# Will this change to a Trainium2 kernel pass its check?

The kernel runs 3 model parts in a row (ditl, santa, persimmon) on the 8 cores of one Trainium2 chip. It is written with Tile and Bass and kept as a source tree under src/, which a build step joins into one file. The check builds it, runs it in the instruction-level simulator with the race detector on, and compares the outputs with a reference. The source before the change passes.

## The change

~~~diff
--- a/src/ditl/ffn.py
+++ b/src/ditl/ffn.py
@@ -1,14 +1,16 @@
-from src.common import bias
+from src.common import bias, norm
 from src.common.section import section
 from src.common.types import ACT
 from src.ditl import out
 from src.santa import fold
+def hidden(m):
+    return [getattr(m, f"hid{i}") for i in range(4)]
 def up(env, m):
     nc, a = env.nc, env.arena
     with section(env, "a_up") as s:
         freed = []
         for j in range(8):
-            ps, w = a.bank(4 + j % 4), env.stream.get(f"a_up{j}")
+            ps, w, hid = a.bank(4 + j % 4), env.stream.get(f"a_up{j}"), hidden(m)[j // 2]
             if j >= 4:
                 nc.tensor.wait_ge(s.act.sem, freed[j - 4])
             for i in range(4):
@@ -18,25 +20,31 @@
             s.free(s.pe, w)
             for i in range(4):
                 n = 4 * j + i
-                s.act.up(nc.scalar.activation(m.hid[:, n, :], ps[:, i * 128 : (i + 1) * 128], ACT.Gelu_apprx_tanh, bias=m.bmod[:, 48 + n : 49 + n]))
+                s.act.up(nc.scalar.activation(hid[:, n % 8, :], ps[:, i * 128 : (i + 1) * 128], ACT.Gelu_apprx_tanh, bias=m.bmod[:, 48 + n : 49 + n]))
             freed.append(s.act.n)
-        s.free(s.pe, m.h2, *a.banks(4, 5, 6, 7))
-        s.free(s.act, m.hid, m.bmod, *a.banks(4, 5, 6, 7))
+            if j >= 4:
+                s.free(s.act, *a.banks(4 + j % 4))
+            if j % 2:
+                s.free(s.act, hid)
+        s.free(s.pe, m.h2)
+        s.free(s.act, m.bmod)
 def down(env, m):
-    nc, a, c = env.nc, env.arena, env.consts
+    nc, a, c, work = env.nc, env.arena, env.consts, env.santa.work
     fold.weights(env, env.santa)
     with section(env, "a_down", 1) as s:
-        for nb in range(2):
-            bias.start(nc, a.bank(nb), c.ones, m.brow, 1, slice(nb * 512, (nb + 1) * 512))
-        for k in range(32):
-            w = env.stream.get(f"a_down{k // 4}")
-            for nb in range(2):
-                last = nc.tensor.matmul(a.bank(nb), m.hid[:, k, :], w[:, k % 4, nb * 512 : (nb + 1) * 512], start=False, stop=k == 31)
-            if k % 4 == 3:
+        for i, cols in enumerate(out.PARTS):
+            bank = a.bank(i)[:, 0 : cols.stop - cols.start]
+            bias.start(nc, bank, c.ones, m.brow, 1, cols)
+            for k in range(32):
+                w = env.stream.get(f"a_down{k // 4}")
+                last = nc.tensor.matmul(bank, hidden(m)[k // 8][:, k % 8, :], w[:, k % 4, cols], start=False, stop=k == 31)
+                if cols is out.PARTS[-1] and k % 4 == 3:
+                    s.pe.up(last)
+                    s.free(s.pe, w)
+            if cols is not out.PARTS[-1]:
                 s.pe.up(last)
-                s.free(s.pe, w)
-        for nb in range(2):
-            out.residual(env, m, s, m.y, m.x1, nb, a.bank(nb), m.gate1)
-        s.free(s.pe, m.hid, m.brow, c.ones, *a.banks(0, 1))
-        s.free(s.dve, m.tmp, m.x1, m.gate1, m.y, *a.banks(0, 1))
+            out.residual(env, m, s, m.y, m.x1, cols, bank, m.gate1)
+            norm.stats(nc, s, m.y[:, cols], work, i)
+        s.free(s.pe, *hidden(m), m.brow, c.ones)
+        s.free(s.dve, m.tmp, m.x1, m.gate1, m.y, work, *a.banks(0, 2))
 
--- a/src/ditl/layer.py
+++ b/src/ditl/layer.py
@@ -19,6 +19,7 @@
     for name in ("b_mod", "b_up"):
         pack.load(nc.sync, name, env.ins["ditl_" + name])
     bias.load(nc.sync, m.brow, [env.ins[name][:] for name in ("ditl_b_o", "ditl_b_down")])
+    mod.load_gates(env, m)
     return pack
 def attention_half(env):
     nc, tc = env.nc, env.tc
@@ -38,16 +39,15 @@
         qkv.fold(env, m, 1)
         pack.turn(nc, env.arena.bank(7), c.ident)
         pack.out(nc, m.bmod[:], "b_mod", "b_up")
+        consts.build_sums(env)
         warm.up(env, 6, 5)
         qkv.first(env, m)
         attention.early(env, m)
-        consts.build_sums(env)
         qkv.second(env, m)
         env.stream.hold()
         weights.mod(env, 1)
         weights.out(env)
         weights.up(env, range(0, 8))
-        mod.load_gates(env, m)
         attention.run(env, m)
         exchange.gather(cc, 3, m.z1[:], m.part1[:], "R i f -> S R (i f)")
         for g, mix in enumerate((m.mix0, m.mix1)):
--- a/src/ditl/ln.py
+++ b/src/ditl/ln.py
@@ -22,7 +22,7 @@
         s.free(s.pool, m.work, c.minus_half)
 def second(env, m, s, idle):
     nc, c = env.nc, env.consts
-    ready = norm.normalise(nc, s, m.xn[:], norm.chunks(m.x1), m.work, 2, cfg.EPS, c.minus_half, idle=idle)
+    ready = norm.normalise(nc, s, m.xn[:], norm.chunks(m.x1), m.work, 3, cfg.EPS, c.minus_half, idle=idle)
     banks = norm.places(env, 2, 8)
     a, b = norm.turn(nc, s, banks, [m.xn[:, k * 128 : (k + 1) * 128] for k in range(8)], c.ident[:], ready)
     nc.vector.wait_ge(s.pe.sem, a)
--- a/src/ditl/out.py
+++ b/src/ditl/out.py
@@ -2,8 +2,9 @@
 from src.common.section import section
 from src.common.types import ADD, MUL
 from src.ditl import ln
-def residual(env, m, s, out, x, nb, bank, gate):
-    nc, cols = env.nc, slice(nb * 512, nb * 512 + 512)
+PARTS = (slice(0, 512), slice(512, 768), slice(768, 1024))
+def residual(env, m, s, out, x, cols, bank, gate):
+    nc = env.nc
     nc.vector.wait_ge(s.pe.sem, s.pe.n)
     n = s.dve.up(nc.vector.tensor_tensor(out=m.tmp[:, cols], in0=bank, in1=gate[:, cols], op=MUL))
     nc.vector.wait_ge(s.dve.sem, n)
@@ -14,18 +15,18 @@
     nc, a, c = env.nc, env.arena, env.consts
     ws = [env.stream.get(f"a_o{j}") for j in range(2)]
     with section(env, "a_out", 1) as s:
-        for nb in range(2):
-            cols = slice(nb * 512, (nb + 1) * 512)
-            bias.start(nc, a.bank(nb), c.ones, m.brow, 0, cols)
+        for i, cols in enumerate(PARTS):
+            bank = a.bank((0, 1, 6)[i])[:, 0 : cols.stop - cols.start]
+            bias.start(nc, bank, c.ones, m.brow, 0, cols)
             for r in range(8):
-                last = nc.tensor.matmul(a.bank(nb), m.mixes[:, r].rearrange("p g i -> p (g i)"), ws[r // 4][:, r % 4, cols], start=False, stop=r == 7)
+                last = nc.tensor.matmul(bank, m.mixes[:, r].rearrange("p g i -> p (g i)"), ws[r // 4][:, r % 4, cols], start=False, stop=r == 7)
             s.pe.up(last)
-            if nb == 0:
+            if i == 0:
                 env.stream.go(nc.tensor)
-            residual(env, m, s, m.x1, m.x, nb, a.bank(nb), m.gate0)
-            norm.stats(nc, s, m.x1[:, cols], m.work, nb)
-        s.free(s.pe, *ws, m.mixes, m.brow, c.ones, *a.banks(0))
-        s.free(s.dve, m.tmp, m.x, m.x1, m.gate0, m.work, *a.banks(0))
+            residual(env, m, s, m.x1, m.x, cols, bank, m.gate0)
+            norm.stats(nc, s, m.x1[:, cols], m.work, i)
+        s.free(s.pe, *ws, m.mixes, m.brow, c.ones)
+        s.free(s.dve, m.tmp, m.x, m.x1, m.gate0, m.work, *a.banks(0, 6))
 def norm_second(env, m):
     c, a = env.consts, env.arena
     with section(env, "a_ln2", 1) as s:
--- a/src/ditl/plan.py
+++ b/src/ditl/plan.py
@@ -19,7 +19,7 @@
     "pt": ([128, 2, 8, 512], BF16, A + 12 * KB),
     "xs0": ([128, 8, 8, 64], BF16, A + 12 * KB),
     "xs1": ([128, 8, 8, 64], BF16, A + 20 * KB),
-    "hid": ([128, 32, 128], BF16, A + 28 * KB),
+    **{f"hid{i}": ([128, 8, 128], BF16, A + (28 + 2 * i) * KB) for i in range(4)},
     "wf": ([128, 3, 8, 128], BF16, A + 28 * KB),
     "xt": ([128, 2, 8, 64], BF16, A + 34 * KB),
     "sh": ([128, 8], BF16, A + 36 * KB),
--- a/src/santa/attention.py
+++ b/src/santa/attention.py
@@ -1,5 +1,6 @@
 from src.common.section import section
 from src.common.types import ACT, AX, BF16, MAX
+from src.santa import qkv
 ITEMS = [(t, h) for t in (5, 4, 3, 2, 1, 0) for h in (0, 1)]
 N = len(ITEMS)
 class Attention:
@@ -7,11 +8,12 @@
         self.env, self.m, self.s, self.nc, self.c = env, m, s, env.nc, env.consts
         zero = [0] * (N + 5)
         self.maxed, self.weighed, self.turned, self.out, self.mixed, self.normed, self.back, self.last = (list(zero) for _ in range(8))
+        self.rest = qkv.Rest(env, m, s)
     def scores(self, i):
         nc, m, s, c, (t, h) = self.nc, self.m, self.s, self.c, ITEMS[i]
         pair, n = self.env.arena.bank(2 * (i % 2), 2), (t + 1) * 128
         q = m.q[:, h, t * 128 : (t + 1) * 128]
-        nc.tensor.wait_ge(s.act.sem, self.weighed[i - 2])
+        nc.tensor.wait_ge(s.act.sem, max(self.weighed[i - 2], self.rest.queries[h] if t < 3 else 0))
         for lo in range(0, n, 512):
             hi, bank = min(lo + 512, n), pair[:, lo // 512, :]
             last = nc.tensor.matmul(bank[:, : hi - lo], q, m.kt[:, lo:hi], start=True, stop=hi < n)
@@ -37,7 +39,9 @@
     def mix(self, i):
         nc, m, s, t = self.nc, self.m, self.s, ITEMS[i][0]
         bank = self.env.arena.bank(6 + i % 2)[:, 0:128]
-        nc.tensor.wait_ge(s.dve.sem, max(self.out[i], self.last[i - 2]))
+        nc.tensor.wait_ge(s.dve.sem, max(self.out[i], self.last[i - 2], self.rest.values if i == 0 else 0))
+        if i == 1:
+            nc.tensor.wait_ge(s.act.sem, self.rest.queries[0])
         for j in range(t + 1):
             last = nc.tensor.matmul(bank, m.pt[:, i % 2, j * 128 : (j + 1) * 128], m.v[:, j, :], start=j == 0, stop=j == t)
         self.mixed[i] = s.pe.up(last)
@@ -62,8 +66,11 @@
             for step, at in ((a.scores, i), (a.turn, i - 2), (a.mix, i - 3), (a.finish, i - 4)):
                 if 0 <= at < N:
                     step(at)
-        everything = env.arena.banks(*range(8))
-        s.free(s.pe, m.q, m.kt, m.v, m.p, m.pt, m.mixq, c.ident, c.causal_t, *everything)
-        s.free(s.dve, m.nm, m.sums, m.rec, m.pt, *everything)
-        s.free(s.act, m.p, m.nm, m.sums, m.rec, m.mixq, *everything)
+            a.rest.step(i)
+        banks = env.arena.banks
+        s.free(s.pe, m.q, m.kt, m.v, m.p, m.pt, m.mixq, c.ident, c.causal_t)
+        s.free(s.dve, m.v, m.sums, m.rec, m.pt, *banks(6, 7))
+        s.free(s.dve, *banks(4, 5), at=a.out[N - 1])
+        s.free(s.act, m.q, *banks(0, 2), at=a.weighed[N - 1])
+        s.free(s.act, m.p, m.nm, m.sums, m.rec, m.mixq)
 
--- a/src/santa/ffn.py
+++ b/src/santa/ffn.py
@@ -3,7 +3,7 @@
 from src.common.types import ACT, ADD
 from src.santa import config as cfg
 def up(env, m, g, part, bias, hold_pool=False):
-    nc, a, h2s, hid = env.nc, env.arena, (m.h2s0, m.h2s1)[g], (m.hid0, m.hid1)[g]
+    nc, a, h2s, hid = env.nc, env.arena, (m.h2s0, m.h2s1)[g], getattr(m, f"hid{g}{part}")
     ws = [env.stream.get(f"b_up{j}") for j in range(4)]
     with section(env, f"b_up{g}{part}", part % 2) as s:
         groups = Groups(env, s, (4, 5))
@@ -12,13 +12,12 @@
                 for k in range(cfg.KT):
                     last = nc.tensor.matmul(bank[:, 0:384], ws[k // 4][:, k % 4, n * 128 : (n + 1) * 128], h2s[:, :, k, :], start=k == 0, stop=k == cfg.KT - 1)
                 return last
-            out = hid[:, n, :].rearrange("p (t s i) -> p s t i", t=3, s=8)
+            out = hid[:, n % 2, :].rearrange("p (t s i) -> p s t i", t=3, s=8)
             gelu = lambda bank: [nc.scalar.activation(out, bank[:, 0:384].rearrange("p (s t i) -> p s t i", s=8, t=3), ACT.Gelu_apprx_tanh, bias=m.cols[:, bias + n : bias + n + 1])]
             groups.run(matmuls, (nc.scalar, s.act, gelu))
             if hold_pool and n == 0:
                 nc.gpsimd.wait_ge(s.pe.sem, s.pe.n)
                 env.stream.go(nc.tensor)
-            s.free(s.pe, a.psum[4 + n % 2])
             s.free(s.act, a.psum[4 + n % 2])
         if g == 0 and part == 3:
             nc.scalar.preload_act_table(ACT.Exp)
@@ -26,7 +25,7 @@
         s.free(s.pe, h2s, *ws)
         s.free(s.act, hid, m.cols)
 def down(env, m, g, nb):
-    nc, a, hid = env.nc, env.arena, (m.hid0, m.hid1)[g]
+    nc, a, hids = env.nc, env.arena, [getattr(m, f"hid{g}{i}") for i in range(4)]
     part = (m.part0, m.part1, m.part2, m.part0)[nb] if g else (m.part0, m.part1)[nb % 2]
     ws = [env.stream.get(f"b_down{j}") for j in range(4)]
     with section(env, f"b_down{g}{nb}", nb % 2) as s:
@@ -34,13 +33,12 @@
         for t in range(3):
             def matmuls(bank):
                 for k in range(cfg.HID):
-                    last = nc.tensor.matmul(bank, hid[:, k, t * 128 : (t + 1) * 128], ws[k // 2][:, k % 2, nb * 512 : (nb + 1) * 512], start=k == 0, stop=k == cfg.HID - 1)
+                    last = nc.tensor.matmul(bank, hids[k // 2][:, k % 2, t * 128 : (t + 1) * 128], ws[k // 2][:, k % 2, nb * 512 : (nb + 1) * 512], start=k == 0, stop=k == cfg.HID - 1)
                 return last
             groups.run(matmuls, (nc.scalar, s.act, lambda bank: [nc.scalar.copy(part[:, t, :], bank)]))
-            s.free(s.pe, a.psum[groups.banks[t % 2]])
             s.free(s.act, a.psum[groups.banks[t % 2]])
         env.stream.go(nc.tensor)
-        s.free(s.pe, hid, *ws)
+        s.free(s.pe, *hids, *ws)
         s.free(s.act, part)
     return part
 def add_up(env, m, g, nb, which, stats=None):
@@ -58,7 +56,7 @@
             nc.vector.wait_ge(s.dve.sem, n)
             s.dve.up(nc.vector.bn_stats(out=stats[rows, 6 * nb : 6 * nb + 6], in_=y[rows]))
             s.free(s.dve, stats)
-        s.free(s.pe, z, fold, *a.banks(4 + nb % 2))
+        s.free(s.pe, z, fold)
         s.free(s.dve, y, m.x1, *a.banks(4 + nb % 2))
     return y[rows]
 
--- a/src/santa/layer.py
+++ b/src/santa/layer.py
@@ -15,15 +15,13 @@
     weights.out(env, range(4))
 def attention_half(env):
     tc, m, x = env.tc, env.santa, env.ditl.y
-    with tc.collective(replica_groups=ALL, shared_outs=[m.xs0[:], m.xs1[:], m.kvs[:], m.mixes[:]], sems=4) as cc:
-        warm.up(env, 6, 7)
+    with tc.collective(replica_groups=ALL, shared_outs=[m.xs0[:], m.xs1[:], m.mixes[:]], sems=3) as cc:
+        warm.up(env, 2, 7)
         ln.first(env, m, x)
+        for slot, (g, xs) in enumerate(((1, m.xs1), (0, m.xs0))):
+            exchange.gather(cc, slot, xs[:], m.xt[:, g], "R p k i -> S p R k i")
         env.pack_b.out(env.nc, m.cols[:], "b_q", "b_m")
         fold.bias_out(env, m)
-        exchange.gather(cc, 0, m.xs1[:], m.xt[:, 1], "R p k i -> S p R k i")
-        qkv.keys_values(env, m)
-        exchange.gather(cc, 2, m.kvs[:], m.kv[:], "R p k t -> S p R k t")
-        exchange.gather(cc, 1, m.xs0[:], m.xt[:, 0], "R p k i -> S p R k i")
         env.stream.hold()
         weights.out(env, range(4, 8))
         weights.up(env, (0, 1))
@@ -32,12 +30,12 @@
         env.stream.hold()
         weights.up(env, (2, 3))
         persimmon_weights.keys(env)
-        warm.up(env, 24, 3)
-        qkv.queries(env, m)
-        qkv.order(env, m)
+        warm.up(env, 14, 3)
+        qkv.later(env, m)
+        qkv.keys(env, m)
         attention.run(env, m)
         for g, mix in ((1, m.mix1), (0, m.mix0)):
-            exchange.scatter(cc, 3, m.mixes[:, :, :, 64 * g : 64 * g + 48], mix[:], "R p h (S i) -> S p R h i", wait=g == 0, acquire=m.mixes[:])
+            exchange.scatter(cc, 2, m.mixes[:, :, :, 64 * g : 64 * g + 48], mix[:], "R p h (S i) -> S p R h i", wait=g == 0, acquire=m.mixes[:])
     warm.up(env, 16, 3)
     at = {name: env.pack_b.at[name][0] for name in env.pack_b.at}
     with tc.collective(replica_groups=ALL, shared_outs=[env.y0_all[:, :, :], m.h2s1[:]], sems=2) as cc:
--- a/src/santa/ln.py
+++ b/src/santa/ln.py
@@ -1,4 +1,4 @@
-from src.common import norm
+from src.common import norm, warm
 from src.common.section import section
 from src.common.types import ACT, ADD, BF16, MUL
 from src.santa import config as cfg
@@ -7,9 +7,7 @@
 def first(env, m, x):
     nc, c, a = env.nc, env.consts, env.arena
     with section(env, "b_ln1") as s:
-        for i in range(2):
-            norm.stats(nc, s, x[:, i * 512 : (i + 1) * 512], m.work, i)
-        ready = norm.normalise(nc, s, m.xn[:], norm.chunks(x), m.work, 2, cfg.EPS, c.minus_half)[-1]
+        ready = norm.normalise(nc, s, m.xn[:], norm.chunks(x), m.work, 3, cfg.EPS, c.minus_half, idle=warm.pace(env, 3))[-1]
         banks = norm.places(env, 0, 8)
         one, two = norm.turn(nc, s, banks, [m.xn[:, k:1024:8] for k in range(8)], c.ident[:], [ready] * 2)
         for i, (eng, up, n, lo, hi, copy) in enumerate(((nc.vector, s.dve, one, 0, 5, nc.vector.tensor_copy), (nc.scalar, s.act, two, 5, 8, nc.scalar.copy))):
@@ -19,11 +17,11 @@
         nc.scalar.preload_act_table(ACT.Exp)
         s.free(s.dve, x, m.xn, m.work, m.xt, c.minus_half, *a.banks(0))
         s.free(s.act, m.xt, *a.banks(0))
-        s.free(s.pe, c.ident, m.xn, *a.banks(0))
+        s.free(s.pe, c.ident, m.xn, c.ones, c.blocks, *a.banks(2))
         s.free(s.pool, m.work, c.minus_half)
-def second(env, m, s, cols):
+def second(env, m, s, cols, idle):
     nc, c, a = env.nc, env.consts, env.arena
-    ready = norm.normalise(nc, s, m.xn2[:], norm.chunks(m.x1), m.work, 4, cfg.EPS, c.minus_half)
+    ready = norm.normalise(nc, s, m.xn2[:], norm.chunks(m.x1), m.work, 5, cfg.EPS, c.minus_half, idle=idle)
     banks = norm.places(env, 0, 16)
     for b, n in enumerate(norm.turn(nc, s, banks, [m.xn2[:, k * 128 : (k + 1) * 128] for k in range(16)], c.ident[:], ready)):
         eng = (nc.vector, nc.scalar)[b % 2]
--- a/src/santa/out.py
+++ b/src/santa/out.py
@@ -1,4 +1,4 @@
-from src.common import bias, norm
+from src.common import bias, norm, warm
 from src.common.section import section
 from src.common.types import ADD
 from src.santa import ln
@@ -7,12 +7,15 @@
     bias.load(env.nc.sync, m.brow, halves)
 def part(nb):
     return slice(nb * 512, (nb + 1) * 512), slice(nb % 2 * 512, (nb % 2 + 1) * 512)
+PARTS = [(nb, slice(0, 512), 4 + nb) for nb in range(3)] + [(3, slice(0, 256), 7), (3, slice(256, 512), 3)]
+def within(whole, cols):
+    return slice(whole.start + cols.start, whole.start + cols.stop)
 def run(env, m, x, cols):
     nc, a, c, added = env.nc, env.arena, env.consts, []
     ws = [env.stream.get(f"b_o{j}") for j in range(8)]
     with section(env, "b_out", 1) as s:
-        for nb in range(4):
-            bank, (wide, half) = a.bank(4 + nb), part(nb)
+        for i, (nb, piece, b) in enumerate(PARTS):
+            bank, (wide, half) = a.bank(b)[:, 0 : piece.stop - piece.start], (within(whole, piece) for whole in part(nb))
             bias.start(nc, bank, c.ones, m.brow, nb // 2, half)
             for k in range(16):
                 last = nc.tensor.matmul(bank, m.mixes[:, k // 2, k % 2, :], ws[k // 2][:, k % 2, wide], start=False, stop=k == 15)
@@ -21,17 +24,17 @@
             nc.vector.wait_ge(s.pe.sem, s.pe.up(last))
             added.append(s.dve.up(nc.vector.tensor_tensor(out=m.x1[:, wide], in0=bank, in1=x[:, half], op=ADD)))
             nc.vector.wait_ge(s.dve.sem, added[-1])
-            norm.stats(nc, s, m.x1[:, wide], m.work, nb)
+            norm.stats(nc, s, m.x1[:, wide], m.work, i)
         s.free(s.pe, *ws, m.mixes)
         s.free(s.dve, x)
         for nb in range(4):
-            nc.tensor.wait_ge(s.dve.sem, added[nb])
+            nc.tensor.wait_ge(s.dve.sem, added[nb + nb // 3])
             last = bias.start(nc, a.bank(4 + nb), c.ones, m.brow, 2 + nb // 2, part(nb)[1], stop=True)
         s.pe.up(last)
-        s.free(s.pe, m.brow, c.ones, *a.banks(4, 5, 6, 7))
-        ln.second(env, m, s, cols)
-        s.free(s.pe, m.xn2, c.ident, *a.banks(0, 2))
-        s.free(s.dve, m.x1, m.xn2, m.work, m.cols, m.h2, *a.banks(0, 2, 4, 5, 6, 7))
+        s.free(s.pe, m.brow, *a.banks(4, 5, 6, 7))
+        ln.second(env, m, s, cols, warm.pace(env, 3))
+        s.free(s.pe, m.xn2, c.ident, c.ones, c.blocks, *a.banks(2))
+        s.free(s.dve, m.x1, m.xn2, m.work, m.cols, m.h2, *a.banks(0, 2))
         s.free(s.act, m.h2, m.cols, *a.banks(0, 2))
         s.free(s.pool, m.work, c.minus_half)
 def add_bias(env, m):
--- a/src/santa/plan.py
+++ b/src/santa/plan.py
@@ -15,15 +15,13 @@
     "xt": ([128, 2, 8, 48], BF16, A + 40 * KB),
     "xs0": ([128, 8, 8, 48], BF16, A + 12 * KB),
     "xs1": ([128, 8, 8, 48], BF16, A + 18 * KB),
-    "kv": ([128, 2, 96], BF16, A + 42 * KB),
-    "kvs": ([128, 8, 2, 96], BF16, A + 24 * KB),
     "q": ([128, 2, 768], BF16, A + 28 * KB),
     "kt": ([128, 768], BF16, A + 31 * KB),
     "vt": ([128, 768], BF16, A + 32 * KB + 512),
     "v": ([128, 6, 128], BF16, A + 34 * KB),
     "mixes": ([128, 8, 2, 128], BF16, A + 36 * KB),
-    "p": ([128, 3, 768], BF16, A + 44 * KB),
-    "pt": ([128, 2, 768], BF16, A + 49 * KB),
+    "p": ([128, 3, 768], BF16, A + 18 * KB),
+    "pt": ([128, 2, 768], BF16, A + 24 * KB),
     "mixq": ([128, 2, 128], BF16, A + 52 * KB),
     "nm": ([128, 12], F32, A + 52 * KB + 512),
     "sums": ([128, 12], F32, A + 52 * KB + 576),
@@ -35,8 +33,7 @@
     "h2": ([128, 2, 16, 48], BF16, A + 24 * KB),
     "h2s1": ([128, 8, 16, 48], BF16, A + 40 * KB),
     "h2s0": ([128, 8, 16, 48], BF16, A + 52 * KB),
-    "hid0": ([128, 8, 384], BF16, A + 28 * KB),
-    "hid1": ([128, 8, 384], BF16, A + 34 * KB),
+    **{f"hid{g}{i}": ([128, 2, 384], BF16, A + (28 + 6 * g) * KB + 1536 * i) for g in range(2) for i in range(4)},
     "part0": ([128, 3, 512], BF16, A + 20 * KB),
     "part1": ([128, 3, 512], BF16, A + 23 * KB),
     "part2": ([128, 3, 512], BF16, A),
--- a/src/santa/qkv.py
+++ b/src/santa/qkv.py
@@ -1,55 +1,56 @@
-from src.common.groups import Groups
 from src.common.section import section
-from src.common.types import ACT, BF16
+from src.common.types import ACT, ADD, BF16, MUL
 from src.santa import config as cfg
-def keys_values(env, m):
+Q0, Q1, K, V = range(4)
+def project(env, m, s, g, i, b, eng, go=False):
+    nc, xs, bank, cols = env.nc, (m.xs0, m.xs1)[g], env.arena.bank(b)[:, 0:384], slice(384 * g, 384 * g + 384)
+    for k in range(8):
+        last = nc.tensor.matmul(bank, m.wf[:, k, 128 * i : 128 * i + 128], xs[:, :, k, :], start=k == 0, stop=k == 7)
+        if go and k == 0:
+            env.stream.go(nc.tensor)
+    out, scale, bias = (m.q[:, 0, cols], m.q[:, 1, cols], m.kt[:, cols], m.vt[:, cols])[i], cfg.SCALE if i < K else 1.0, m.bias[:, i : i + 1]
+    eng.wait_ge(s.pe.sem, s.pe.up(last))
+    if eng is nc.vector:
+        return s.dve.up(nc.vector.tensor_scalar(out=out, in0=bank, scalar1=scale, scalar2=bias, op0=MUL, op1=ADD))
+    return s.act.up(nc.scalar.activation(out, bank, ACT.Identity, bias=bias, scale=scale))
+def turn_values(env, m, s, g, count, n, bank):
+    nc = env.nc
+    nc.tensor.wait_ge(count.sem, n)
+    for t in range(3):
+        last = nc.tensor.transpose(bank[:, 128 * t : 128 * t + 128], m.vt[:, 384 * g + 128 * t : 384 * g + 128 * t + 128], env.consts.ident[:])
+    nc.vector.wait_ge(s.pe.sem, s.pe.up(last))
+    return s.dve.up(nc.vector.tensor_copy(m.v[:, 3 * g : 3 * g + 3, :], bank.rearrange("p (t f) -> p t f", t=3)))
+def later(env, m):
+    nc, a, c = env.nc, env.arena, env.consts
+    with section(env, "b_qkv1") as s:
+        project(env, m, s, 1, K, 4, nc.scalar)
+        s.free(s.act, *a.banks(4))
+        n = project(env, m, s, 1, V, 5, nc.vector)
+        s.free(s.dve, *a.banks(5))
+        project(env, m, s, 1, Q0, 6, nc.scalar)
+        turn_values(env, m, s, 1, s.dve, n, a.bank(0).bitcast(BF16)[:, 0:384])
+        project(env, m, s, 1, Q1, 7, nc.vector)
+        s.free(s.pe, m.xs1, m.wf, m.vt, c.ident)
+        s.free(s.act, m.kt, m.q, m.bias, *a.banks(6))
+        s.free(s.dve, m.vt, m.v, m.q, m.bias, *a.banks(0, 7))
+def keys(env, m):
     nc, a = env.nc, env.arena
-    with section(env, "b_kv", 1) as s:
-        for i in range(2):
-            ps = a.bank(4 + i)[:, 0:96]
-            for k in range(8):
-                last = nc.tensor.matmul(ps, m.wf[:, k, 256 + 128 * i : 384 + 128 * i], m.xt[:, :, k, :], start=k == 0, stop=k == 7)
-            n, bias = s.pe.up(last), m.bias[:, 2 + i : 3 + i]
-            (nc.vector, nc.scalar)[i].wait_ge(s.pe.sem, n)
-            if i == 0:
-                s.dve.up(nc.vector.tensor_scalar_add(m.kv[:, i, :], ps, bias))
-            else:
-                s.act.up(nc.scalar.activation(m.kv[:, i, :], ps, ACT.Identity, bias=bias))
-        s.free(s.pe, m.wf, m.xt, *a.banks(4, 5))
-        s.free(s.dve, m.kv, m.bias, *a.banks(4))
-        s.free(s.act, m.kv, m.bias, *a.banks(5))
-def queries(env, m):
-    nc, a = env.nc, env.arena
-    with section(env, "b_q") as s:
-        groups = Groups(env, s, (4, 5, 6, 7))
-        for g, xs in ((1, m.xs1), (0, m.xs0)):
-            for h in range(2):
-                def matmuls(bank):
-                    for k in range(8):
-                        last = nc.tensor.matmul(bank[:, 0:384], m.wf[:, k, h * 128 : (h + 1) * 128], xs[:, :, k, :], start=k == 0, stop=k == 7)
-                        if g + h + k == 0:
-                            env.stream.go(nc.tensor)
-                    return last
-                out, bias = m.q[:, h, g * 384 : (g + 1) * 384], m.bias[:, h : h + 1]
-                groups.run(matmuls, (nc.scalar, s.act, lambda bank: [nc.scalar.activation(out, bank[:, 0:384], ACT.Identity, bias=bias, scale=cfg.SCALE)]))
-            s.free(s.pe, xs)
-        s.free(s.pe, m.wf, *a.banks(4, 5, 6, 7))
-        s.free(s.act, m.q, m.bias, *a.banks(4, 5, 6, 7))
-def order(env, m):
-    nc, a, c = env.nc, env.arena, env.consts
-    ps = a.bank(0).bitcast(BF16)
-    with section(env, "b_order", 1) as s:
-        for g in range(2):
-            for i, (dst, copy, up) in enumerate(((m.kt, nc.scalar.copy, s.act), (m.vt, nc.vector.tensor_copy, s.dve))):
-                src = m.kvs[:, :, i, g * 48 : (g + 1) * 48]
-                up.up(copy(dst[:, g * 384 : (g + 1) * 384].rearrange("p (r i) -> p r i", r=8), src))
-        s.free(s.act, m.kt, m.kvs)
-        s.free(s.dve, m.kvs)
-        nc.tensor.wait_ge(s.dve.sem, s.dve.n)
-        for t in range(6):
-            last = nc.tensor.transpose(ps[:, t * 128 : (t + 1) * 128], m.vt[:, t * 128 : (t + 1) * 128], c.ident[:])
-        nc.vector.wait_ge(s.pe.sem, s.pe.up(last))
-        s.dve.up(nc.vector.tensor_copy(m.v[:], ps[:, 0:768].rearrange("p (t f) -> p t f", t=6)))
-        s.free(s.pe, m.vt, c.ident, *a.banks(0))
-        s.free(s.dve, m.vt, m.v, *a.banks(0))
+    with section(env, "b_k0", 1) as s:
+        project(env, m, s, 0, K, 5, nc.scalar, go=True)
+        s.free(s.pe, m.xs0, m.wf)
+        s.free(s.act, m.kt, m.bias, *a.banks(5))
+class Rest:
+    def __init__(self, env, m, s):
+        self.env, self.m, self.s, self.bank, self.queries = env, m, s, env.arena.bank, [0, 0]
+    def step(self, i):
+        env, m, s, act = self.env, self.m, self.s, self.env.nc.scalar
+        if i == 1:
+            self.vt = project(env, m, s, 0, V, 6, act)
+        if i == 2:
+            self.values = turn_values(env, m, s, 0, s.act, self.vt, self.bank(6).bitcast(BF16)[:, 640:1024])
+            self.queries[0] = project(env, m, s, 0, Q0, 7, act)
+        if i == 4:
+            self.queries[1] = project(env, m, s, 0, Q1, 1, act)
+            s.free(s.pe, m.xs0, m.wf, m.vt)
+            s.free(s.act, m.vt, m.bias)
 
~~~

## Review

Nothing has been printed yet beyond the change itself, which rewrites the Santa attention projections, splits hid tiles, moves p and pt, and drops several frees. Which files does src/ hold, so that the places of stream, norm and warm can be opened?

~~~text
$ wc -l src/*
    1 src/NAME
  206 src/build.py
   28 src/common/arena.py
    6 src/common/bias.py
   15 src/common/columns.py
   57 src/common/consts.py
    9 src/common/env.py
   36 src/common/exchange.py
   18 src/common/groups.py
   29 src/common/norm.py
   26 src/common/section.py
   37 src/common/stream.py
   13 src/common/tokens.py
   15 src/common/types.py
   17 src/common/warm.py
    5 src/common/weights.py
   85 src/ditl/attention.py
    6 src/ditl/config.py
   41 src/ditl/ffn.py
   80 src/ditl/layer.py
   35 src/ditl/ln.py
   64 src/ditl/mod.py
   36 src/ditl/out.py
   72 src/ditl/pipeline.py
   48 src/ditl/plan.py
   96 src/ditl/qkv.py
   17 src/ditl/weights.py
   24 src/main.py
    5 src/persimmon/config.py
   22 src/persimmon/keys.py
   46 src/persimmon/layer.py
   22 src/persimmon/ln.py
   15 src/persimmon/out.py
   40 src/persimmon/plan.py
   25 src/persimmon/prepare.py
   23 src/persimmon/proj.py
   50 src/persimmon/rotate.py
   24 src/persimmon/scores.py
   25 src/persimmon/softmax.py
   51 src/persimmon/values.py
   13 src/persimmon/weights.py
   68 src/santa/attention.py
    5 src/santa/config.py
   63 src/santa/ffn.py
   39 src/santa/fold.py
  132 src/santa/layer.py
   37 src/santa/ln.py
   44 src/santa/out.py
   45 src/santa/plan.py
   54 src/santa/qkv.py
   14 src/santa/weights.py
   10 src/schedule.py
 1994 total
~~~

How does src/santa/layer.py order the sections of the Santa layer, the prefetch weights and the collectives before the change?

~~~text
$ cat -n src/santa/layer.py | sed -n '1,80p'
1	from src.common import exchange, warm
2	from src.common.types import ALL
3	from src.ditl import layer as ditl
4	from src.persimmon import layer as persimmon
5	from src.persimmon import weights as persimmon_weights
6	from src.santa import attention, ffn, fold, ln, out, plan, qkv, weights
7	def load(env):
8	    env.santa = env.arena.table("b", plan.TABLE)
9	    env.pack_b = fold.load(env, env.santa)
10	    env.nc.vector.memset(env.santa.mixes[:], 0.0)
11	def early(env):
12	    nc, m = env.nc, env.santa
13	    env.pack_b.turn(nc, env.arena.bank(3), env.consts.ident)
14	    fold.bias(env, m)
15	    weights.out(env, range(4))
16	def attention_half(env):
17	    tc, m, x = env.tc, env.santa, env.ditl.y
18	    with tc.collective(replica_groups=ALL, shared_outs=[m.xs0[:], m.xs1[:], m.kvs[:], m.mixes[:]], sems=4) as cc:
19	        warm.up(env, 6, 7)
20	        ln.first(env, m, x)
21	        env.pack_b.out(env.nc, m.cols[:], "b_q", "b_m")
22	        fold.bias_out(env, m)
23	        exchange.gather(cc, 0, m.xs1[:], m.xt[:, 1], "R p k i -> S p R k i")
24	        qkv.keys_values(env, m)
25	        exchange.gather(cc, 2, m.kvs[:], m.kv[:], "R p k t -> S p R k t")
26	        exchange.gather(cc, 1, m.xs0[:], m.xt[:, 0], "R p k i -> S p R k i")
27	        env.stream.hold()
28	        weights.out(env, range(4, 8))
29	        weights.up(env, (0, 1))
30	        out.load(env, m)
31	        persimmon.load(env)
32	        env.stream.hold()
33	        weights.up(env, (2, 3))
34	        persimmon_weights.keys(env)
35	        warm.up(env, 24, 3)
36	        qkv.queries(env, m)
37	        qkv.order(env, m)
38	        attention.run(env, m)
39	        for g, mix in ((1, m.mix1), (0, m.mix0)):
40	            exchange.scatter(cc, 3, m.mixes[:, :, :, 64 * g : 64 * g + 48], mix[:], "R p h (S i) -> S p R h i", wait=g == 0, acquire=m.mixes[:])
41	    warm.up(env, 16, 3)
42	    at = {name: env.pack_b.at[name][0] for name in env.pack_b.at}
43	    with tc.collective(replica_groups=ALL, shared_outs=[env.y0_all[:, :, :], m.h2s1[:]], sems=2) as cc:
44	        ditl.finish(env, cc, 1)
45	        out.run(env, m, x, (at["g_m"], at["b_m"]))
46	        exchange.gather(cc, 0, m.h2s1[:], m.h2[:, 1], "R p k i -> S p R k i")
47	    env.b_up = at["b_up"]
48	    persimmon.coefficients(env)
49	    persimmon.turn_keys(env)
50	    out.add_bias(env, m)
51	    warm.up(env, 4, 3)
52	def down(env, cc, slot, g, nb):
53	    m = env.santa
54	    part = ffn.down(env, m, g, nb)
55	    exchange.scatter(cc, slot, getattr(m, f"z{nb}")[:], part[:], "R (S i) t f -> S (R i) t f", i=16)
56	def add_up(env, cc, slot, g, nb, which):
57	    m, dst = env.santa, env.y1[g][nb]
58	    y = ffn.add_up(env, m, g, nb, which, env.persimmon.work if g else None)
59	    exchange.to_core_0(env, cc, slot, [dst[r] for r in range(8)], y, dst)
60	def store(env, g, nb):
61	    cols = slice(nb * 512, (nb + 1) * 512)
62	    with exchange.on_core_0(env):
63	        env.nc.sync.dma_start(out=env.outs[1][384 * g : 384 * g + 384, cols].rearrange("(r i) f -> r i f", i=48), in_=env.y1[g][nb])
64	def block_1(env):
65	    tc, m, stream = env.tc, env.santa, env.stream
66	    stream.hold()
67	    weights.down(env)
68	    landing = [m.h2s0[:], m.z0[:], m.z1[:], m.z2[:], m.z3[:], env.y1[1][0:2]]
69	    with tc.collective(replica_groups=ALL, shared_outs=landing, sems=7) as cc:
70	        for part in range(4):
71	            ffn.up(env, m, 1, part, env.b_up, hold_pool=part == 0)
72	            stream.pause()
73	            if part == 0:
74	                exchange.gather(cc, 6, m.h2s0[:], m.h2[:, 0], "R p k i -> S p R k i")
75	        ditl.store(env, (0,))
76	        for nb in range(4):
77	            down(env, cc, nb, 1, nb)
78	            stream.pause()
79	            if nb == 0:
80	                ditl.store(env, (2,))
~~~

The old layer calls exchange.gather, qkv and attention in one collective. What does the old src/santa/attention.py wait for at each step?

~~~text
$ cat -n src/santa/attention.py | sed -n '1,68p'
1	from src.common.section import section
2	from src.common.types import ACT, AX, BF16, MAX
3	ITEMS = [(t, h) for t in (5, 4, 3, 2, 1, 0) for h in (0, 1)]
4	N = len(ITEMS)
5	class Attention:
6	    def __init__(self, env, m, s):
7	        self.env, self.m, self.s, self.nc, self.c = env, m, s, env.nc, env.consts
8	        zero = [0] * (N + 5)
9	        self.maxed, self.weighed, self.turned, self.out, self.mixed, self.normed, self.back, self.last = (list(zero) for _ in range(8))
10	    def scores(self, i):
11	        nc, m, s, c, (t, h) = self.nc, self.m, self.s, self.c, ITEMS[i]
12	        pair, n = self.env.arena.bank(2 * (i % 2), 2), (t + 1) * 128
13	        q = m.q[:, h, t * 128 : (t + 1) * 128]
14	        nc.tensor.wait_ge(s.act.sem, self.weighed[i - 2])
15	        for lo in range(0, n, 512):
16	            hi, bank = min(lo + 512, n), pair[:, lo // 512, :]
17	            last = nc.tensor.matmul(bank[:, : hi - lo], q, m.kt[:, lo:hi], start=True, stop=hi < n)
18	        last = nc.tensor.matmul(bank[:, n - 128 - lo : n - lo], c.ident[:], c.causal_t[:], start=False, stop=True)
19	        nc.vector.wait_ge(s.pe.sem, s.pe.up(last))
20	        flat = pair.rearrange("p b f -> p (b f)")[:, :n]
21	        self.maxed[i] = s.dve.up(nc.vector.tensor_reduce(out=m.nm[:, i : i + 1], in_=flat, axis=AX, op=MAX, negate=True))
22	        nc.scalar.wait_ge(s.dve.sem, self.maxed[i])
23	        nc.scalar.wait_ge(s.pe.sem, self.turned[i - 3])
24	        self.weighed[i] = s.act.up(nc.scalar.activation(m.p[:, i % 3, :n], flat, ACT.Exp, bias=m.nm[:, i : i + 1], accum_out=m.sums[:, i : i + 1]))
25	    def turn(self, i):
26	        nc, m, s, c, n = self.nc, self.m, self.s, self.c, (ITEMS[i][0] + 1) * 128
27	        bank = self.env.arena.bank(4 + i % 2).bitcast(BF16)
28	        nc.tensor.wait_ge(s.act.sem, self.weighed[i])
29	        nc.tensor.wait_ge(s.dve.sem, self.out[i - 2])
30	        for j in range(0, n, 128):
31	            last = nc.tensor.transpose(bank[:, j : j + 128], m.p[:, i % 3, j : j + 128], c.ident[:])
32	        self.turned[i] = s.pe.up(last)
33	        nc.vector.wait_ge(s.act.sem, self.weighed[i])
34	        s.dve.up(nc.vector.reciprocal(m.rec[:, i : i + 1], m.sums[:, i : i + 1]))
35	        nc.vector.wait_ge(s.pe.sem, self.turned[i])
36	        self.out[i] = s.dve.up(nc.vector.tensor_copy(m.pt[:, i % 2, :n], bank[:, :n]))
37	    def mix(self, i):
38	        nc, m, s, t = self.nc, self.m, self.s, ITEMS[i][0]
39	        bank = self.env.arena.bank(6 + i % 2)[:, 0:128]
40	        nc.tensor.wait_ge(s.dve.sem, max(self.out[i], self.last[i - 2]))
41	        for j in range(t + 1):
42	            last = nc.tensor.matmul(bank, m.pt[:, i % 2, j * 128 : (j + 1) * 128], m.v[:, j, :], start=j == 0, stop=j == t)
43	        self.mixed[i] = s.pe.up(last)
44	        nc.scalar.wait_ge(s.pe.sem, self.mixed[i])
45	        nc.scalar.wait_ge(s.dve.sem, self.out[i])
46	        self.normed[i] = s.act.up(nc.scalar.activation(m.mixq[:, i % 2, :], bank, ACT.Copy, scale=m.rec[:, i : i + 1]))
47	    def finish(self, i):
48	        nc, m, s, c, (t, h) = self.nc, self.m, self.s, self.c, ITEMS[i]
49	        bank = self.env.arena.bank(6 + i % 2).bitcast(BF16)[:, 512:640]
50	        nc.tensor.wait_ge(s.act.sem, self.normed[i])
51	        self.back[i] = s.pe.up(nc.tensor.transpose(bank, m.mixq[:, i % 2, :], c.ident[:]))
52	        nc.vector.wait_ge(s.pe.sem, self.back[i])
53	        mix = (m.mix0, m.mix1)[t // 3]
54	        self.last[i] = s.dve.up(nc.vector.tensor_copy(mix[:, h, (t % 3) * 128 : (t % 3 + 1) * 128], bank))
55	        if i in (5, 11):
56	            s.free(s.dve, mix)
57	def run(env, m):
58	    c = env.consts
59	    with section(env, "b_attention") as s:
60	        a = Attention(env, m, s)
61	        for i in range(N + 4):
62	            for step, at in ((a.scores, i), (a.turn, i - 2), (a.mix, i - 3), (a.finish, i - 4)):
63	                if 0 <= at < N:
64	                    step(at)
65	        everything = env.arena.banks(*range(8))
66	        s.free(s.pe, m.q, m.kt, m.v, m.p, m.pt, m.mixq, c.ident, c.causal_t, *everything)
67	        s.free(s.dve, m.nm, m.sums, m.rec, m.pt, *everything)
68	        s.free(s.act, m.p, m.nm, m.sums, m.rec, m.mixq, *everything)
~~~

How does src/common/norm.py choose the chunks and columns of the statistics, and can it take three or five chunks with the idle keyword?

~~~text
$ cat -n src/common/norm.py | sed -n '1,29p'
1	from src.common.types import ADD, BF16, MUL, POW, SUB
2	def stats(nc, s, x, work, i):
3	    return s.dve.up(nc.vector.bn_stats(out=work[:, 6 * i : 6 * i + 6], in_=x))
4	def normalise(nc, s, out, x, work, groups, eps, minus_half, rows=slice(0, 128), idle=lambda count, n: None):
5	    w, at = work[rows], 6 * groups
6	    nc.vector.wait_ge(s.dve.sem, s.dve.n)
7	    idle(s.dve, 2)
8	    n = s.dve.up(nc.vector.bn_aggr(out=w[:, at : at + 2], in_=w[:, :at]))
9	    nc.vector.wait_ge(s.dve.sem, n)
10	    n = s.dve.up(nc.vector.tensor_scalar(out=w[:, at + 2 : at + 3], in0=w[:, at + 1 : at + 2], scalar1=eps, scalar2=None, op0=ADD))
11	    idle(s.dve, 4)
12	    nc.gpsimd.wait_ge(s.dve.sem, n)
13	    r = w[:, at + 3 : at + 4]
14	    n = s.pool.up(nc.gpsimd.tensor_tensor(out=r, in0=w[:, at + 2 : at + 3], in1=minus_half[rows], op=POW))
15	    idle(s.pool, 2)
16	    nc.vector.wait_ge(s.pool.sem, n)
17	    return [s.dve.up(nc.vector.tensor_scalar(out=out[:, i * 512 : (i + 1) * 512], in0=part, scalar1=w[:, at : at + 1], scalar2=r, op0=SUB, op1=MUL))
18	            for i, part in enumerate(x)]
19	def chunks(x):
20	    return [x[:, i : i + 512] for i in range(0, x.shape[1], 512)]
21	def places(env, first, n):
22	    return [(env.arena.bank(first + 2 * (k // 8) + (k % 8 > 4)).bitcast(BF16)[:, at * 128 : (at + 1) * 128]) for k in range(n) for at in ((k % 8) % 5,)]
23	def turn(nc, s, banks, cols, ident, ready):
24	    for k, (dst, src) in enumerate(zip(banks, cols)):
25	        if k % 4 == 0:
26	            nc.tensor.wait_ge(s.dve.sem, ready[k // 4])
27	        last = nc.tensor.transpose(dst, src, ident)
28	        if k % 8 in (4, 7):
29	            yield s.pe.up(last)
~~~

norm.py takes a chunk count as an argument and an idle callable. What does src/common/warm.py do in pace and up, and which bank, consts and semaphores does it touch inside a section?

~~~text
$ cat -n src/common/warm.py | sed -n '1,17p'
1	from src.common.section import section
2	def one(env, bank):
3	    c = env.consts
4	    return env.nc.tensor.matmul(env.arena.bank(bank), c.ones[:], c.blocks[:].rearrange("p b f -> p (b f)"), start=True, stop=True)
5	def pace(env, bank):
6	    def f(count, n):
7	        env.nc.tensor.wait_ge(count.sem, count.n)
8	        for _ in range(n):
9	            one(env, bank)
10	    return f
11	def up(env, n, bank, which=0):
12	    c = env.consts
13	    with section(env, "warm", which) as s:
14	        for _ in range(n):
15	            last = one(env, bank)
16	        s.pe.up(last)
17	        s.free(s.pe, c.ones, c.blocks, *env.arena.banks(bank))
~~~

warm.py line 7 makes TensorE wait on the running count. Hazards: eight a_down tiles live at once, unequal bn_aggr chunks. How many slots does src/common/stream.py hold, and does get repeat safely?

~~~text
$ cat -n src/common/stream.py | sed -n '1,37p'
1	from src.common.types import BF16, KB
2	SLOT = 8 * KB
3	SLOTS = 12
4	RING = 104 * KB
5	CACHE = 80 * KB
6	class Stream:
7	    def __init__(self, env):
8	        self.env, self.loads = env, {}
9	        self.sems = [env.tc.alloc_semaphore(f"slot{i}") for i in range(SLOTS + 3)]
10	        self.gate, self.held, self.opened, self.passed = env.tc.alloc_semaphore("gate"), 0, 0, 0
11	        self.paused = env.tc.alloc_semaphore("paused")
12	    def hold(self):
13	        self.held += 1
14	    def pause(self):
15	        self.held += 1
16	        self.passed = self.held
17	        with self.env.tc.tile_critical(name="pause", done={(self.paused, 1): []}):
18	            self.env.nc.sync.wait_ge(self.gate, self.held)
19	            self.env.nc.sync.nop().then_inc(self.paused, 1)
20	    def go(self, engine):
21	        self.opened += 1
22	        engine.nop().then_inc(self.gate, 1)
23	    def load(self, name, shape, srcs, slot):
24	        at = RING + slot * SLOT if slot < SLOTS else CACHE + (slot - SLOTS) * SLOT
25	        t = self.env.arena.place(f"w_{name}", shape, BF16, at)
26	        parts, done, sem = srcs(t), {}, self.sems[slot]
27	        with self.env.tc.tile_critical(name=f"load_{name}", done=done):
28	            if self.passed < self.held:
29	                self.passed = self.held
30	                self.env.nc.sync.wait_ge(self.gate, self.held)
31	            for view, src in parts:
32	                self.env.nc.sync.dma_start(out=view, in_=src).then_inc(sem, 16)
33	            done[(sem, 16 * len(parts))] = [t[:]]
34	        self.loads[name] = t
35	        return t
36	    def get(self, name):
37	        return self.loads[name]
~~~

stream.py line 37 shows get is a plain lookup. In src/common/consts.py, when are ones and blocks made?

~~~text
$ cat -n src/common/consts.py | sed -n '1,57p'
1	from concourse import mybir
2	from src.common.types import ADD, AX, BF16, F32, P, POW
3	TABLE = {
4	    "ident": ([P, P], BF16, 0),
5	    "ones": ([P, P], BF16, 256),
6	    "blocks": ([P, 4, P], BF16, 512),
7	    "causal": ([P, P], BF16, 1536),
8	    "causal_t": ([P, P], BF16, 1792),
9	    "ident32": ([P, P], F32, 2048),
10	    "ones32": ([P, P], F32, 2560),
11	    "minus_half": ([P, 1], F32, 3072),
12	    "sixteen": ([P, 16], F32, 3104),
13	    "fold": ([P, 3, 48], BF16, 3168),
14	    "eight": ([P, 8], F32, 3456),
15	    "first8": ([P, 8], BF16, 3488),
16	    "stack": ([P, 64], BF16, 3520),
17	    "pairs": ([48, 24], F32, 3648),
18	    "unused": ([P, 1], F32, 3776),
19	    "parity": ([48, 2], F32, 3744),
20	}
21	NEG = -(2.0**100)
22	def build(env):
23	    nc, c = env.nc, env.arena.table("const", TABLE)
24	    env.consts = c
25	    pick, eq = nc.gpsimd.affine_select, mybir.AluOpType.is_equal
26	    nc.gpsimd.memset(c.ones32[:], 1.0)
27	    pick(out=c.ident32[:], in_=c.ones32[:], pattern=[[-1, P]], compare_op=eq, fill=0.0, base=0, channel_multiplier=1)
28	    nc.gpsimd.memset(c.ones[:], 1.0)
29	    pick(out=c.ident[:], in_=c.ones[:], pattern=[[-1, P]], compare_op=eq, fill=0.0, base=0, channel_multiplier=1)
30	    nc.gpsimd.memset(c.minus_half[:], -0.5)
31	    return c
32	def build_rest(env):
33	    nc, c = env.nc, env.consts
34	    pick, eq, ge = nc.gpsimd.affine_select, mybir.AluOpType.is_equal, mybir.AluOpType.is_ge
35	    for b in range(4):
36	        for lo in (0, 64):
37	            pick(out=c.blocks[lo : lo + 64, b, :], in_=c.ones[lo : lo + 64, :], pattern=[[0, P]], compare_op=eq, fill=0.0, base=-b, channel_multiplier=1)
38	    for mask, step in ((c.causal, 1), (c.causal_t, -1)):
39	        nc.gpsimd.memset(mask[:], 0.0)
40	        pick(out=mask[:], in_=mask[:], pattern=[[step, P]], compare_op=ge, fill=NEG, base=0, channel_multiplier=-step)
41	    nc.gpsimd.memset(c.fold[:], 0.0)
42	    ready_pool(env)
43	def ready_pool(env, rows=slice(0, P)):
44	    c = env.consts
45	    env.nc.gpsimd.tensor_tensor(out=c.unused[rows], in0=c.ones32[rows, 0:1], in1=c.minus_half[rows], op=POW)
46	def build_sums(env):
47	    nc, c = env.nc, env.consts
48	    add = lambda out, in_: nc.vector.tensor_reduce(out=out, in_=in_, axis=AX, op=ADD)
49	    add(c.sixteen[:], c.ident32[:].rearrange("p (r i) -> p i r", i=16))
50	    for t in range(3):
51	        nc.vector.tensor_copy(c.fold[:, t, 16 * t : 16 * t + 16], c.sixteen[:])
52	    add(c.eight[:], c.ident32[:].rearrange("p (r i) -> p r i", i=16))
53	    nc.vector.tensor_copy(c.first8[:], c.ident[:, 0:128:16])
54	    for lo in (0, 64):
55	        nc.vector.tensor_copy(c.stack[lo : lo + 64, :], c.ident[lo : lo + 64, lo : lo + 64])
56	    add(c.pairs[:], c.ident32[0:48, 0:48].rearrange("p (g b) -> p g b", b=2))
57	    add(c.parity[:], c.ident32[0:48, 0:48].rearrange("p (g b) -> p b g", b=2))
~~~

Which slots serve a_down, a_o and the Santa weights, and in which order does the schedule call santa.load, santa.early and load_next?

~~~text
$ grep -rnE 'slots?=|range\([0-9, ]*\)\)?, *\(|^    rows\(|load_next|early\(|\.load\(env|attention_half\(env|feed_forward_half|KV_SLOT|m\.rows|pack_b|def down|def up|def out|def projections|def keys' src
src/ditl/layer.py:13:            mod.load(env, m)
src/ditl/layer.py:17:    qkv.load(env, m)
src/ditl/layer.py:18:    pack = columns.Pack(m.rows)
src/ditl/layer.py:23:def attention_half(env):
src/ditl/layer.py:43:        attention.early(env, m)
src/ditl/layer.py:58:def feed_forward_half(env, load_next):
src/ditl/layer.py:68:    load_next(env)
src/ditl/attention.py:61:def early(env, m):
src/ditl/weights.py:4:    env.stream.load(f"a_mod{part}", [128, cols.stop - cols.start], lambda t: [(t[:], env.ins["ditl_w_mod"][:, cols])], slot=(0, 6)[part])
src/ditl/weights.py:7:        env.stream.load(f"a_{name}{j}", [128, 4, 1024], lambda t, j=j: [(t[:], tiled(env.ins[f"ditl_w_{name}"], 4 * j, 4))], slot=slots[j])
src/ditl/weights.py:9:    env.stream.load("a_qkv", [128, 3, 8, 128], lambda t: [(t[:, i], env.ins[f"ditl_w_{n}"].rearrange("(p k) c -> p k c", k=8)) for i, n in enumerate("qkv")], slot=2)
src/ditl/weights.py:10:def out(env):
src/ditl/weights.py:11:    rows(env, "o", (8, 9))
src/ditl/weights.py:12:def up(env, js):
src/ditl/weights.py:15:        env.stream.load(f"a_up{j}", [128, 8, 512], lambda t, part=part: [(t[:], tiled(env.ins["ditl_w_up"], 0, 8, part))], slot=(10, 11, 0, 1, 2, 3, 4, 5)[j])
src/ditl/weights.py:16:def down(env, js):
src/ditl/weights.py:17:    rows(env, "down", (6, 7, 10, 11, 0, 1, 2, 3), js)
src/ditl/ffn.py:6:def up(env, m):
src/ditl/ffn.py:25:def down(env, m):
src/ditl/pipeline.py:13:    def out(self, k):
src/schedule.py:5:    ditl.attention_half(env)
src/schedule.py:6:    ditl.feed_forward_half(env, santa.load)
src/schedule.py:7:    santa.early(env)
src/schedule.py:8:    santa.attention_half(env)
src/common/warm.py:11:def up(env, n, bank, which=0):
src/common/section.py:6:    def up(self, inst, by=1):
src/common/columns.py:13:    def out(self, nc, dst, first, last):
src/santa/layer.py:9:    env.pack_b = fold.load(env, env.santa)
src/santa/layer.py:11:def early(env):
src/santa/layer.py:13:    env.pack_b.turn(nc, env.arena.bank(3), env.consts.ident)
src/santa/layer.py:16:def attention_half(env):
src/santa/layer.py:21:        env.pack_b.out(env.nc, m.cols[:], "b_q", "b_m")
src/santa/layer.py:30:        out.load(env, m)
src/santa/layer.py:31:        persimmon.load(env)
src/santa/layer.py:42:    at = {name: env.pack_b.at[name][0] for name in env.pack_b.at}
src/santa/layer.py:52:def down(env, cc, slot, g, nb):
src/santa/fold.py:9:    pack = columns.Pack(m.rows)
src/santa/weights.py:2:def projections(env):
src/santa/weights.py:4:    load("b_kv", [128, 2, 2, 8, 128], lambda t: [(t[:, i], ins[n].rearrange("(h p k) c -> p h k c", **shape)) for i, n in enumerate(("santa_w_k", "santa_w_v"))], slot=8)
src/santa/weights.py:5:    load("b_q", [128, 2, 8, 256], lambda t: [(t[:], ins["santa_w_q"].rearrange("(h p k) c -> p h k c", **shape))], slot=9)
(58 lines in all)
~~~

The fold code itself is still unread. In src/santa/fold.py, which tiles do load, weights, bias and bias_out write, and on which engines?

~~~text
$ cat -n src/santa/fold.py | sed -n '1,39p'
1	from src.common import columns
2	from src.common.section import section
3	from src.common.types import ADD, MUL
4	from src.santa import config as cfg
5	def load(env, m):
6	    nc = env.nc
7	    for i, name in enumerate(("santa_g_a", "santa_b_a")):
8	        nc.sync.dma_start(out=m.ga[:, i], in_=env.ins[name][:].rearrange("(h p k) -> p h k", p=128, k=8))
9	    pack = columns.Pack(m.rows)
10	    for name in ("b_q", "b_k", "b_v", "b_up", "g_m", "b_m"):
11	        pack.load(nc.sync, name, env.ins["santa_" + name])
12	    return pack
13	def weights(env, m):
14	    nc, wkv, wq = env.nc, env.stream.get("b_kv"), env.stream.get("b_q")
15	    with section(env, "b_fold", 1) as s:
16	        s.dve.up(nc.vector.tensor_copy(m.ga32[:], m.ga[:]))
17	        nc.vector.wait_ge(s.dve.sem, s.dve.n)
18	        for k in range(8):
19	            for i, (w1, w2, view) in enumerate((
20	                (wq[:, 0, k, :], wq[:, 1, k, :], lambda t: t),
21	                (wkv[:, :, 0, k, :], wkv[:, :, 1, k, :], lambda t: t.rearrange("p (i c) -> p i c", i=2)),
22	            )):
23	                n = s.dve.up(nc.vector.tensor_scalar_mul(view(m.fold[:, i, :]), w2, m.ga32[:, 0, 1, k : k + 1]))
24	                nc.vector.wait_ge(s.dve.sem, n)
25	                s.dve.up(nc.vector.scalar_tensor_tensor(out=view(m.wf[:, k, 256 * i : 256 * i + 256]), in0=w1, scalar=m.ga32[:, 0, 0, k : k + 1], in1=view(m.fold[:, i, :]), op0=MUL, op1=ADD))
26	        s.free(s.dve, m.ga, m.ga32, m.fold, m.wf, wkv, wq)
27	def bias(env, m):
28	    nc, wkv, wq, ps = env.nc, env.stream.get("b_kv"), env.stream.get("b_q"), env.arena.bank(6)
29	    with section(env, "b_bias", 0) as s:
30	        for i in range(4):
31	            for h in range(2):
32	                for k in range(8):
33	                    w = wq[:, h, k, 128 * i : 128 * i + 128] if i < 2 else wkv[:, i - 2, h, k, :]
34	                    last = nc.tensor.matmul(ps[:, i : i + 1], w, m.ga[:, 1, h, k : k + 1], start=h + k == 0, stop=h * k == 7)
35	        s.pe.up(last)
36	        s.free(s.pe, wkv, wq, m.ga, *env.arena.banks(6))
37	def bias_out(env, m):
38	    env.nc.vector.tensor_tensor(out=m.bias[:], in0=env.arena.bank(6)[:, 0:4], in1=m.cols[:, 0:4], op=ADD)
39	    env.nc.vector.tensor_scalar_mul(m.bias[:, 0:2], m.bias[:, 0:2], cfg.SCALE)
~~~

fold.py lines 28 and 38 keep bias in bank 6; a_down slots are eight distinct ones. santa layer.py line 13 turns pack_b into bank 3, the bank that ln.first now warms before pack_b.out. Does src/common/columns.py leave the packed columns in that PSUM bank until out?

~~~text
$ cat -n src/common/columns.py | sed -n '1,15p'
1	from src.common.types import BF16, P
2	class Pack:
3	    def __init__(self, rows):
4	        self.rows, self.at, self.used, self.bank = rows, {}, 0, None
5	    def load(self, eng, name, vector):
6	        n = vector.shape[0] // P
7	        self.at[name] = (self.used, n)
8	        eng.dma_start(out=self.rows[self.used : self.used + n, :], in_=vector[:].rearrange("(n p) -> n p", p=P))
9	        self.used += n
10	    def turn(self, nc, bank, ident):
11	        self.bank = bank.bitcast(BF16)[:, : self.used]
12	        nc.tensor.transpose(self.bank, self.rows[: self.used, :], ident[: self.used, : self.used])
13	    def out(self, nc, dst, first, last):
14	        lo, hi = self.at[first][0], sum(self.at[last])
15	        nc.vector.tensor_copy(dst, self.bank[:, lo:hi])
~~~

columns.py lines 11 to 15 keep the packed columns in PSUM until out, and layer.py lines 13, 20 and 21 put ln.first between. In src/santa/ln.py, which old frees and copies does first hold, in what order around normalise, and did the old version keep TensorE off bank 3?

~~~text
$ cat -n src/santa/ln.py | sed -n '1,37p'
1	from src.common import norm
2	from src.common.section import section
3	from src.common.types import ACT, ADD, BF16, MUL
4	from src.santa import config as cfg
5	def halves(ap):
6	    return ap.rearrange("p k (g i) -> p g k i", g=2)[:, :, :, 0:48]
7	def first(env, m, x):
8	    nc, c, a = env.nc, env.consts, env.arena
9	    with section(env, "b_ln1") as s:
10	        for i in range(2):
11	            norm.stats(nc, s, x[:, i * 512 : (i + 1) * 512], m.work, i)
12	        ready = norm.normalise(nc, s, m.xn[:], norm.chunks(x), m.work, 2, cfg.EPS, c.minus_half)[-1]
13	        banks = norm.places(env, 0, 8)
14	        one, two = norm.turn(nc, s, banks, [m.xn[:, k:1024:8] for k in range(8)], c.ident[:], [ready] * 2)
15	        for i, (eng, up, n, lo, hi, copy) in enumerate(((nc.vector, s.dve, one, 0, 5, nc.vector.tensor_copy), (nc.scalar, s.act, two, 5, 8, nc.scalar.copy))):
16	            eng.wait_ge(s.pe.sem, n)
17	            src = halves(a.bank(i).bitcast(BF16)[:, 0 : (hi - lo) * 128].rearrange("p (k t) -> p k t", k=hi - lo))
18	            up.up(copy(m.xt[:, :, lo:hi, :], src))
19	        nc.scalar.preload_act_table(ACT.Exp)
20	        s.free(s.dve, x, m.xn, m.work, m.xt, c.minus_half, *a.banks(0))
21	        s.free(s.act, m.xt, *a.banks(0))
22	        s.free(s.pe, c.ident, m.xn, *a.banks(0))
23	        s.free(s.pool, m.work, c.minus_half)
24	def second(env, m, s, cols):
25	    nc, c, a = env.nc, env.consts, env.arena
26	    ready = norm.normalise(nc, s, m.xn2[:], norm.chunks(m.x1), m.work, 4, cfg.EPS, c.minus_half)
27	    banks = norm.places(env, 0, 16)
28	    for b, n in enumerate(norm.turn(nc, s, banks, [m.xn2[:, k * 128 : (k + 1) * 128] for k in range(16)], c.ident[:], ready)):
29	        eng = (nc.vector, nc.scalar)[b % 2]
30	        eng.wait_ge(s.pe.sem, n)
31	        for k in range(8 * (b // 2) + 5 * (b % 2), 8 * (b // 2) + (5, 8)[b % 2]):
32	            gain, bias = (m.cols[:, i + k : i + k + 1] for i in cols)
33	            out, src = m.h2[:, :, k, :], banks[k].rearrange("p (g i) -> p g i", g=2)[:, :, 0:48]
34	            if b % 2 == 0:
35	                s.dve.up(nc.vector.tensor_scalar(out=out, in0=src, scalar1=gain, scalar2=bias, op0=MUL, op1=ADD))
36	            else:
37	                s.act.up(nc.scalar.activation(out, src, ACT.Identity, bias=bias, scale=gain))
~~~

The old ln.first text shows what pace is added to. Where do the packed columns go after pack_b.out in src/santa/ffn.py, that is, which biases of the up projection come from m.cols and over which n?

~~~text
$ cat -n src/santa/ffn.py | sed -n '1,63p'
1	from src.common.groups import Groups
2	from src.common.section import section
3	from src.common.types import ACT, ADD
4	from src.santa import config as cfg
5	def up(env, m, g, part, bias, hold_pool=False):
6	    nc, a, h2s, hid = env.nc, env.arena, (m.h2s0, m.h2s1)[g], (m.hid0, m.hid1)[g]
7	    ws = [env.stream.get(f"b_up{j}") for j in range(4)]
8	    with section(env, f"b_up{g}{part}", part % 2) as s:
9	        groups = Groups(env, s, (4, 5))
10	        for n in (2 * part, 2 * part + 1):
11	            def matmuls(bank):
12	                for k in range(cfg.KT):
13	                    last = nc.tensor.matmul(bank[:, 0:384], ws[k // 4][:, k % 4, n * 128 : (n + 1) * 128], h2s[:, :, k, :], start=k == 0, stop=k == cfg.KT - 1)
14	                return last
15	            out = hid[:, n, :].rearrange("p (t s i) -> p s t i", t=3, s=8)
16	            gelu = lambda bank: [nc.scalar.activation(out, bank[:, 0:384].rearrange("p (s t i) -> p s t i", s=8, t=3), ACT.Gelu_apprx_tanh, bias=m.cols[:, bias + n : bias + n + 1])]
17	            groups.run(matmuls, (nc.scalar, s.act, gelu))
18	            if hold_pool and n == 0:
19	                nc.gpsimd.wait_ge(s.pe.sem, s.pe.n)
20	                env.stream.go(nc.tensor)
21	            s.free(s.pe, a.psum[4 + n % 2])
22	            s.free(s.act, a.psum[4 + n % 2])
23	        if g == 0 and part == 3:
24	            nc.scalar.preload_act_table(ACT.Exp)
25	        env.stream.go(nc.tensor)
26	        s.free(s.pe, h2s, *ws)
27	        s.free(s.act, hid, m.cols)
28	def down(env, m, g, nb):
29	    nc, a, hid = env.nc, env.arena, (m.hid0, m.hid1)[g]
30	    part = (m.part0, m.part1, m.part2, m.part0)[nb] if g else (m.part0, m.part1)[nb % 2]
31	    ws = [env.stream.get(f"b_down{j}") for j in range(4)]
32	    with section(env, f"b_down{g}{nb}", nb % 2) as s:
33	        groups = Groups(env, s, (6, 7) if nb % 2 == 0 else (7, 6))
34	        for t in range(3):
35	            def matmuls(bank):
36	                for k in range(cfg.HID):
37	                    last = nc.tensor.matmul(bank, hid[:, k, t * 128 : (t + 1) * 128], ws[k // 2][:, k % 2, nb * 512 : (nb + 1) * 512], start=k == 0, stop=k == cfg.HID - 1)
38	                return last
39	            groups.run(matmuls, (nc.scalar, s.act, lambda bank: [nc.scalar.copy(part[:, t, :], bank)]))
40	            s.free(s.pe, a.psum[groups.banks[t % 2]])
41	            s.free(s.act, a.psum[groups.banks[t % 2]])
42	        env.stream.go(nc.tensor)
43	        s.free(s.pe, hid, *ws)
44	        s.free(s.act, part)
45	    return part
46	def add_up(env, m, g, nb, which, stats=None):
47	    nc, a, fold, rows = env.nc, env.arena, env.consts.fold, slice(64 * g, 64 * g + 48)
48	    z, ps, cols = getattr(m, f"z{nb}"), env.arena.bank(4 + nb % 2), slice(nb * 512, (nb + 1) * 512)
49	    y = getattr(m, f"y{nb}")
50	    with section(env, f"b_sum{g}{nb}", which) as s:
51	        for t in range(3):
52	            last = nc.tensor.matmul(ps[rows], fold[:, t, :], z[:, t, :], start=t == 0, stop=t == 2)
53	        if g == 0 and nb == 3:
54	            env.stream.go(nc.tensor)
55	        nc.vector.wait_ge(s.pe.sem, s.pe.up(last))
56	        n = s.dve.up(nc.vector.tensor_tensor(out=y[rows], in0=ps[rows], in1=m.x1[rows, cols], op=ADD))
57	        if stats is not None:
58	            nc.vector.wait_ge(s.dve.sem, n)
59	            s.dve.up(nc.vector.bn_stats(out=stats[rows, 6 * nb : 6 * nb + 6], in_=y[rows]))
60	            s.free(s.dve, stats)
61	        s.free(s.pe, z, fold, *a.banks(4 + nb % 2))
62	        s.free(s.dve, y, m.x1, *a.banks(4 + nb % 2))
63	    return y[rows]
~~~

santa ffn.py lines 10 and 16 take the eight up biases from m.cols for n equal to 2*part and 2*part + 1; the bn_aggr hazard stays open. Does the changed kernel finish with values that differ from the reference?

## Verdict

1. The change adds idle=warm.pace(env, 3) to Santa ln.first, in section b_ln1.
2. santa/layer.py line 13 turns the packed biases into bank 3, and columns.py lines 11 to 15 leave them in PSUM until out. Line 21 copies them after ln.first (line 20). Old ln.first wrote banks 0 and 1 (ln.py line 13, norm.py line 22), so bank 3 survived.
3. Now warm.py line 4 writes the whole of bank 3 with start=True between turn and out. A race is unlikely, but out copies warm products.
4. blocks (consts.py lines 35 to 37) has two ones per column; each product is 2.0, likely read in BF16 as 0.0 and 2.0 alternately: finite. m.cols then spoils bias_out, the norm gains and the up biases (ffn.py line 16).
5. Closed: a_down needs eight tiles at once, in eight distinct slots (ditl/weights.py line 17). In attention, bank 1 is free at step 4, since items from 4 on have n at most 512; mix 0 waits for values and mix 1 for queries[0].
6. Open: bn_aggr with unequal chunks. Step 3 weighs most: wrong values.

Forecast: wrong values.

## The check

~~~text
tile_stack_ditl_santa_persimmon.py: 50 modules, 1850 lines
Relative error of output 0 in the simulator: 2.409e-03
Relative error of output 1 in the simulator: 3.122e+00
Relative error of output 2 in the simulator: 3.098e+00
E   AssertionError: relative error 3.121625e+00 > 2e-2 in output 1
E   assert 3.1216253476224853 < 0.02
1 failed
~~~

## Finding the cause

The run ended with output 0 within bounds and outputs 1 and 2 off by about 3.1, so wrong values in Santa and after it. In the changed src/santa/ln.py, at which lines stand the pace on bank 3 and its release?

~~~text
$ cat -n src/santa/ln.py | sed -n '1,36p'
1	from src.common import norm, warm
2	from src.common.section import section
3	from src.common.types import ACT, ADD, BF16, MUL
4	from src.santa import config as cfg
5	def halves(ap):
6	    return ap.rearrange("p k (g i) -> p g k i", g=2)[:, :, :, 0:48]
7	def first(env, m, x):
8	    nc, c, a = env.nc, env.consts, env.arena
9	    with section(env, "b_ln1") as s:
10	        ready = norm.normalise(nc, s, m.xn[:], norm.chunks(x), m.work, 3, cfg.EPS, c.minus_half, idle=warm.pace(env, 3))[-1]
11	        banks = norm.places(env, 0, 8)
12	        one, two = norm.turn(nc, s, banks, [m.xn[:, k:1024:8] for k in range(8)], c.ident[:], [ready] * 2)
13	        for i, (eng, up, n, lo, hi, copy) in enumerate(((nc.vector, s.dve, one, 0, 5, nc.vector.tensor_copy), (nc.scalar, s.act, two, 5, 8, nc.scalar.copy))):
14	            eng.wait_ge(s.pe.sem, n)
15	            src = halves(a.bank(i).bitcast(BF16)[:, 0 : (hi - lo) * 128].rearrange("p (k t) -> p k t", k=hi - lo))
16	            up.up(copy(m.xt[:, :, lo:hi, :], src))
17	        nc.scalar.preload_act_table(ACT.Exp)
18	        s.free(s.dve, x, m.xn, m.work, m.xt, c.minus_half, *a.banks(0))
19	        s.free(s.act, m.xt, *a.banks(0))
20	        s.free(s.pe, c.ident, m.xn, c.ones, c.blocks, *a.banks(2))
21	        s.free(s.pool, m.work, c.minus_half)
22	def second(env, m, s, cols, idle):
23	    nc, c, a = env.nc, env.consts, env.arena
24	    ready = norm.normalise(nc, s, m.xn2[:], norm.chunks(m.x1), m.work, 5, cfg.EPS, c.minus_half, idle=idle)
25	    banks = norm.places(env, 0, 16)
26	    for b, n in enumerate(norm.turn(nc, s, banks, [m.xn2[:, k * 128 : (k + 1) * 128] for k in range(16)], c.ident[:], ready)):
27	        eng = (nc.vector, nc.scalar)[b % 2]
28	        eng.wait_ge(s.pe.sem, n)
29	        for k in range(8 * (b // 2) + 5 * (b % 2), 8 * (b // 2) + (5, 8)[b % 2]):
30	            gain, bias = (m.cols[:, i + k : i + k + 1] for i in cols)
31	            out, src = m.h2[:, :, k, :], banks[k].rearrange("p (g i) -> p g i", g=2)[:, :, 0:48]
32	            if b % 2 == 0:
33	                s.dve.up(nc.vector.tensor_scalar(out=out, in0=src, scalar1=gain, scalar2=bias, op0=MUL, op1=ADD))
34	            else:
35	                s.act.up(nc.scalar.activation(out, src, ACT.Identity, bias=bias, scale=gain))
~~~

ln.py is to be repaired by another bank for the pace. Which lines of the changed src/santa name banks 3, 6 and 7 between early and qkv.later, so that a bank is found which holds nothing while ln.first runs?

~~~text
$ grep -rnE 'warm\.(up|pace)|arena\.bank\(|banks\(|a\.bank\(|pack_b|project\(|bias_out|ln\.first|later\(' src/santa
src/santa/layer.py:9:    env.pack_b = fold.load(env, env.santa)
src/santa/layer.py:13:    env.pack_b.turn(nc, env.arena.bank(3), env.consts.ident)
src/santa/layer.py:19:        warm.up(env, 2, 7)
src/santa/layer.py:20:        ln.first(env, m, x)
src/santa/layer.py:23:        env.pack_b.out(env.nc, m.cols[:], "b_q", "b_m")
src/santa/layer.py:24:        fold.bias_out(env, m)
src/santa/layer.py:33:        warm.up(env, 14, 3)
src/santa/layer.py:34:        qkv.later(env, m)
src/santa/layer.py:39:    warm.up(env, 16, 3)
src/santa/layer.py:40:    at = {name: env.pack_b.at[name][0] for name in env.pack_b.at}
src/santa/layer.py:49:    warm.up(env, 4, 3)
src/santa/layer.py:100:        persimmon.project(env)
src/santa/fold.py:28:    nc, wkv, wq, ps = env.nc, env.stream.get("b_kv"), env.stream.get("b_q"), env.arena.bank(6)
src/santa/fold.py:36:        s.free(s.pe, wkv, wq, m.ga, *env.arena.banks(6))
src/santa/fold.py:37:def bias_out(env, m):
src/santa/fold.py:38:    env.nc.vector.tensor_tensor(out=m.bias[:], in0=env.arena.bank(6)[:, 0:4], in1=m.cols[:, 0:4], op=ADD)
src/santa/ln.py:10:        ready = norm.normalise(nc, s, m.xn[:], norm.chunks(x), m.work, 3, cfg.EPS, c.minus_half, idle=warm.pace(env, 3))[-1]
src/santa/ln.py:15:            src = halves(a.bank(i).bitcast(BF16)[:, 0 : (hi - lo) * 128].rearrange("p (k t) -> p k t", k=hi - lo))
src/santa/ln.py:18:        s.free(s.dve, x, m.xn, m.work, m.xt, c.minus_half, *a.banks(0))
src/santa/ln.py:19:        s.free(s.act, m.xt, *a.banks(0))
src/santa/ln.py:20:        s.free(s.pe, c.ident, m.xn, c.ones, c.blocks, *a.banks(2))
src/santa/attention.py:14:        pair, n = self.env.arena.bank(2 * (i % 2), 2), (t + 1) * 128
src/santa/attention.py:29:        bank = self.env.arena.bank(4 + i % 2).bitcast(BF16)
src/santa/attention.py:41:        bank = self.env.arena.bank(6 + i % 2)[:, 0:128]
src/santa/attention.py:53:        bank = self.env.arena.bank(6 + i % 2).bitcast(BF16)[:, 512:640]
src/santa/attention.py:72:        s.free(s.dve, m.v, m.sums, m.rec, m.pt, *banks(6, 7))
src/santa/attention.py:73:        s.free(s.dve, *banks(4, 5), at=a.out[N - 1])
src/santa/attention.py:74:        s.free(s.act, m.q, *banks(0, 2), at=a.weighed[N - 1])
src/santa/ffn.py:46:    z, ps, cols = getattr(m, f"z{nb}"), env.arena.bank(4 + nb % 2), slice(nb * 512, (nb + 1) * 512)
src/santa/ffn.py:60:        s.free(s.dve, y, m.x1, *a.banks(4 + nb % 2))
src/santa/qkv.py:5:def project(env, m, s, g, i, b, eng, go=False):
src/santa/qkv.py:6:    nc, xs, bank, cols = env.nc, (m.xs0, m.xs1)[g], env.arena.bank(b)[:, 0:384], slice(384 * g, 384 * g + 384)
src/santa/qkv.py:23:def later(env, m):
src/santa/qkv.py:26:        project(env, m, s, 1, K, 4, nc.scalar)
src/santa/qkv.py:27:        s.free(s.act, *a.banks(4))
src/santa/qkv.py:28:        n = project(env, m, s, 1, V, 5, nc.vector)
src/santa/qkv.py:29:        s.free(s.dve, *a.banks(5))
src/santa/qkv.py:30:        project(env, m, s, 1, Q0, 6, nc.scalar)
src/santa/qkv.py:31:        turn_values(env, m, s, 1, s.dve, n, a.bank(0).bitcast(BF16)[:, 0:384])
src/santa/qkv.py:32:        project(env, m, s, 1, Q1, 7, nc.vector)
(56 lines in all)
~~~

That list shows part of the bank users of src/santa: it breaks off in qkv.py, before any line of out.py. In the changed src/santa/out.py, do the columns and the five parts read m.cols and bank 3 in an order that keeps the values, so that no second cause of wrong values hides there?

~~~text
$ cat -n src/santa/out.py | sed -n '1,47p'
1	from src.common import bias, norm, warm
2	from src.common.section import section
3	from src.common.types import ADD
4	from src.santa import ln
5	def load(env, m):
6	    halves = [env.ins[name][h : h + 1024] for name in ("santa_b_o", "santa_b_down") for h in (0, 1024)]
7	    bias.load(env.nc.sync, m.brow, halves)
8	def part(nb):
9	    return slice(nb * 512, (nb + 1) * 512), slice(nb % 2 * 512, (nb % 2 + 1) * 512)
10	PARTS = [(nb, slice(0, 512), 4 + nb) for nb in range(3)] + [(3, slice(0, 256), 7), (3, slice(256, 512), 3)]
11	def within(whole, cols):
12	    return slice(whole.start + cols.start, whole.start + cols.stop)
13	def run(env, m, x, cols):
14	    nc, a, c, added = env.nc, env.arena, env.consts, []
15	    ws = [env.stream.get(f"b_o{j}") for j in range(8)]
16	    with section(env, "b_out", 1) as s:
17	        for i, (nb, piece, b) in enumerate(PARTS):
18	            bank, (wide, half) = a.bank(b)[:, 0 : piece.stop - piece.start], (within(whole, piece) for whole in part(nb))
19	            bias.start(nc, bank, c.ones, m.brow, nb // 2, half)
20	            for k in range(16):
21	                last = nc.tensor.matmul(bank, m.mixes[:, k // 2, k % 2, :], ws[k // 2][:, k % 2, wide], start=False, stop=k == 15)
22	                if nb + k == 0:
23	                    env.stream.go(nc.tensor)
24	            nc.vector.wait_ge(s.pe.sem, s.pe.up(last))
25	            added.append(s.dve.up(nc.vector.tensor_tensor(out=m.x1[:, wide], in0=bank, in1=x[:, half], op=ADD)))
26	            nc.vector.wait_ge(s.dve.sem, added[-1])
27	            norm.stats(nc, s, m.x1[:, wide], m.work, i)
28	        s.free(s.pe, *ws, m.mixes)
29	        s.free(s.dve, x)
30	        for nb in range(4):
31	            nc.tensor.wait_ge(s.dve.sem, added[nb + nb // 3])
32	            last = bias.start(nc, a.bank(4 + nb), c.ones, m.brow, 2 + nb // 2, part(nb)[1], stop=True)
33	        s.pe.up(last)
34	        s.free(s.pe, m.brow, *a.banks(4, 5, 6, 7))
35	        ln.second(env, m, s, cols, warm.pace(env, 3))
36	        s.free(s.pe, m.xn2, c.ident, c.ones, c.blocks, *a.banks(2))
37	        s.free(s.dve, m.x1, m.xn2, m.work, m.cols, m.h2, *a.banks(0, 2))
38	        s.free(s.act, m.h2, m.cols, *a.banks(0, 2))
39	        s.free(s.pool, m.work, c.minus_half)
40	def add_bias(env, m):
41	    nc, a = env.nc, env.arena
42	    with section(env, "b_bd", 0) as s:
43	        for nb in range(4):
44	            wide = part(nb)[0]
45	            s.dve.up(nc.vector.tensor_tensor(out=m.x1[:, wide], in0=a.bank(4 + nb), in1=m.x1[:, wide], op=ADD))
46	            s.free(s.dve, *a.banks(4 + nb))
47	        s.free(s.dve, m.x1)
~~~

out.py lines 30 to 35 keep bank 3 ordered: the pace in second follows the read of that bank, so no second cause stood there. In ln.py the pace is on line 10 and its release on line 20, and bank 7 is warmed at layer.py line 19. Do the outputs match once the pace runs on bank 7?

The assertion names output 1 with relative error 3.12; output 2 is off too, and output 0 passes. santa/layer.py line 13 turns the packed biases and gains into bank 3 during early, and columns.py lines 11 to 15 leave them in PSUM until pack_b.out copies them to m.cols at layer.py line 23. In ln.first, called at line 20, the change passes idle=warm.pace(env, 3) to norm.normalise at ln.py line 10. warm.py line 4 then multiplies into the whole of bank 3 with start=True, before the copy, so m.cols takes 0.0 and 2.0 likely in alternation. fold.bias_out, the gains of ln.second and the up activations read those columns.

~~~diff
--- a/src/santa/ln.py
+++ b/src/santa/ln.py
@@ -7,7 +7,7 @@
 def first(env, m, x):
     nc, c, a = env.nc, env.consts, env.arena
     with section(env, "b_ln1") as s:
-        ready = norm.normalise(nc, s, m.xn[:], norm.chunks(x), m.work, 3, cfg.EPS, c.minus_half, idle=warm.pace(env, 3))[-1]
+        ready = norm.normalise(nc, s, m.xn[:], norm.chunks(x), m.work, 3, cfg.EPS, c.minus_half, idle=warm.pace(env, 7))[-1]
         banks = norm.places(env, 0, 8)
         one, two = norm.turn(nc, s, banks, [m.xn[:, k:1024:8] for k in range(8)], c.ident[:], [ready] * 2)
         for i, (eng, up, n, lo, hi, copy) in enumerate(((nc.vector, s.dve, one, 0, 5, nc.vector.tensor_copy), (nc.scalar, s.act, two, 5, 8, nc.scalar.copy))):
@@ -17,7 +17,7 @@
         nc.scalar.preload_act_table(ACT.Exp)
         s.free(s.dve, x, m.xn, m.work, m.xt, c.minus_half, *a.banks(0))
         s.free(s.act, m.xt, *a.banks(0))
-        s.free(s.pe, c.ident, m.xn, c.ones, c.blocks, *a.banks(2))
+        s.free(s.pe, c.ident, m.xn, c.ones, c.blocks, *a.banks(7))
         s.free(s.pool, m.work, c.minus_half)
 def second(env, m, s, cols, idle):
     nc, c, a = env.nc, env.consts, env.arena
~~~

The kernel should build and run, the packed columns in bank 3 should reach m.cols intact, and the three outputs should fall within the bound of 2e-2, so the check should pass. The warm matmuls in ln.first stay, on bank 7.

~~~text
tile_stack_ditl_santa_persimmon.py: 50 modules, 1850 lines
Relative error of output 0 in the simulator: 2.409e-03
Relative error of output 1 in the simulator: 4.773e-03
Relative error of output 2 in the simulator: 5.057e-03
1 passed
~~~

The fix was run again with one part left out at a time (lines of the changed kernel):
- src/santa/ln.py:10: needed; without it: E   concourse._compat.FailWithoutRetryException: tile_critical(done=...) section critical_1997_b_ln1 (traced at src/common/section.py:21): no instruction of the body reads or writes bank7: name an acc
- src/santa/ln.py:20: needed; without it: E   concourse._compat.FailWithoutRetryException: tile_critical(done=...) section critical_1997_b_ln1 (traced at src/common/section.py:21): no instruction of the body reads or writes pair1: name an acc

## Why

In santa/layer.py, pack_b.turn (line 13) transposes the packed biases and gains into PSUM bank 3, and pack_b.out copies them to m.cols (line 23). Inside ln.first, called between them, the change passed warm.pace(env, 3) to norm.normalise, and its matmuls overwrote bank 3 (warm.py line 4). Outputs 1 and 2 then had relative errors of about 3.1. Moving the pace and its release to bank 7, with nothing else altered, brought them to 4.773e-03 and 5.057e-03, and the check passed. No run printed the spoiled m.cols, so its values and the share of each reader are not isolated.

To carry away: the packed columns waited in bank 3 across ln.first, and outputs 1 and 2 failed with ln.first's warm matmuls in that bank but held with ln.first writing other banks.

Read before the verdict: src/santa/layer.py:1-80, src/santa/attention.py:1-68, src/common/norm.py:1-29, src/common/warm.py:1-17, src/common/stream.py:1-37, src/common/consts.py:1-57, src/santa/fold.py:1-39, src/common/columns.py:1-15, src/santa/ln.py:1-37, src/santa/ffn.py:1-63.
